# Will this change to a Trainium2 kernel pass its check?

The kernel runs 3 model parts in a row (pythia1b, helium, granmoe) on the 8 cores of one Trainium2 chip. It is written with Tile and Bass and kept as a source tree under src/, which a build step joins into one file. The check builds it, runs it in the instruction-level simulator with the race detector on, and compares the outputs with a reference. The source before the change passes.

## The change

~~~diff
--- a/src/granmoe/keys.py
+++ b/src/granmoe/keys.py
@@ -1,36 +1,24 @@
+from src.common import evacuate
 from src.common.names import P
 from src.common.order import wait
-from src.granmoe.config import PAIRS, RUN
-STEPS = (RUN + 1) // 2
+from src.granmoe.config import RUN
 def pair(k, s, i):
     nc, p = k.nc, k.gr
     bank = k.banks.next(s)
     wait(nc.tensor, bank.free)
-    for t in range(STEPS):
-        at = 64 * (RUN * i + 2 * t)
-        inst = nc.tensor.matmul(bank.f[:, P * t:P * (t + 1)], lhsT=p.keys[:, at:at + P], rhs=k.use(k.ident)[:], start=True, stop=True)
-    done = k.pe.up(inst)
-    marks = []
-    for odd, (engine, copy, count) in enumerate(((nc.vector, nc.vector.tensor_copy, k.dve), (nc.scalar, nc.scalar.copy, k.act))):
-        n = (RUN + 1 - odd) // 2
-        wait(engine, done)
+    for r in range(RUN):
+        at = 64 * (RUN * i + r)
         for d in range(2):
-            src = bank.f[64 * odd:64 * odd + 64, 0:P * n].rearrange("e (t d q) -> e t d q", d=2, q=64)[:, :, d]
-            dst = p.kt[64 * d:64 * d + 64, i, 64 * odd:64 * odd + P * n - 64]
-            if n > 1:
-                dst = p.kt[64 * d:64 * d + 64, i, 0:64 * RUN].rearrange("e (r q) -> e r q", q=64)[:, odd::2]
-            there = count.up(copy(out=dst, in_=src))
-        marks.append(there)
-        s.frees(there, p.kt)
-    bank.free = marks
+            half = slice(64 * d, 64 * d + 64)
+            inst = nc.tensor.matmul(bank.f[half, 64 * r:64 * r + 64], lhsT=p.keys[half, at:at + 64], rhs=k.use(k.ident)[half, half], start=True, stop=True)
+            done = k.pe.up(inst) if r == RUN - 1 else None
+    there = evacuate.copy(k, nc.scalar if i % 2 else nc.vector, bank, done, p.kt[:, i, 0:64 * RUN], bank.f[:, 0:64 * RUN])
     s.frees(done, p.keys)
-    return marks
+    s.frees(there, p.kt)
+    return there
 def pad(k, s):
-    p, memset = k.gr, k.nc.vector.memset
-    k.dve.up(memset(p.v[:, -64:], 0.0))
-    there = k.dve.up(memset(p.keys[:, -64:], 0.0))
-    s.frees(there, p.keys, p.v)
-    return there
+    there = k.dve.up(k.nc.vector.memset(k.gr.v[:, -64:], 0.0))
+    s.frees(there, k.gr.v)
 def pairs(k, s, which):
     return [pair(k, s, i) for i in which]
 
--- a/src/helium/down.py
+++ b/src/helium/down.py
@@ -1,4 +1,4 @@
-from src.common import matmul
+from src.common import evacuate, matmul
 from src.common.names import ALU, P
 from src.common.order import wait
 from src.helium.config import FF, LAST, ROWS
@@ -6,25 +6,25 @@
 def operands(k, d):
     p = k.he
     return [(p.w_down[f // 2][0:n, f % 2, d * P:(d + 1) * P], p.hid[f][0:n]) for f, n in enumerate(FF)]
-def add_residual(k, s, d, src, done, part, out, rows):
-    row = k.py.y[d % 2]
+def last_rows(k, s, d, src, done):
+    p, row = k.he, k.py.y[d % 2]
     wait(k.nc.vector, done)
-    there = k.dve.up(k.nc.vector.scalar_tensor_tensor(out=out, in0=row[:, d // 2, rows], scalar=0.125, in1=src[:, rows], op0=ALU.mult, op1=ALU.add))
-    s.frees(there, part, row)
+    there = k.dve.up(k.nc.vector.scalar_tensor_tensor(out=p.part24[:, d, :], in0=row[:, d // 2, LAST], scalar=0.125, in1=src[:, LAST], op0=ALU.mult, op1=ALU.add))
+    s.frees(there, p.part24, row)
     return there
-def finish(k, s, d, bank, src, done):
-    part = k.he.part[d // 8]
-    bank.free = add_residual(k, s, d, src, done, part, part[:, d % 8, :], slice(0, ROWS))
+def finish(k, s, d, engine, bank, src, *marks):
+    part = k.he.part[d % 2]
+    s.frees(evacuate.copy(k, engine, bank, list(marks), part[:, d // 2, :], src), part)
 def tiles(k, s, which):
-    p = k.he
-    for d in which:
+    p, nc = k.he, k.nc
+    for i, d in enumerate(which):
         bank = k.banks.next(s)
         done = matmul.group(k, bank, bank.f[:, 0:ROWS], operands(k, d))
-        finish(k, s, d, bank, bank.f[:, 0:ROWS], done)
+        finish(k, s, d, (nc.vector, nc.scalar)[i % 2], bank, bank.f[:, 0:ROWS], done)
     s.frees(done, *p.w_down, *p.hid)
     return done
 def grid(k, s):
-    p, made = k.he, matmul.Grid(k, s, 8, ROWS)
+    p, nc, made = k.he, k.nc, matmul.Grid(k, s, 8, ROWS)
     pairs, n, left = [operands(k, d) for d in range(8)], len(FF), []
     for c in range(n - ONE_BY_ONE):
         for d, both in enumerate(pairs):
@@ -34,12 +34,10 @@
             inst = made.add(d, *both[c], c == n - 1)
         if d % 2:
             done = k.pe.up(inst)
+            aside = [last_rows(k, s, e, made.out(e), done) for e in (d - 1, d)][1]
+            engine = (nc.vector, nc.scalar)[d // 2 % 2]
             for e in (d - 1, d):
-                add_residual(k, s, e, made.out(e), done, p.part24, p.part24[:, e, :], LAST)
-                left.append((k, s, e, made.bank(e), made.out(e), done))
-            finish(*left.pop(0))
-    for one in left:
-        finish(*one)
+                finish(k, s, e, engine, made.bank(e), made.out(e), done, aside)
     s.frees(done, *p.w_down, *p.hid)
     made.close()
 
--- a/src/helium/fold.py
+++ b/src/helium/fold.py
@@ -15,4 +15,7 @@
     s.frees(done, p.recv[j])
     s.frees(there, p.own[j])
     return there
+def arrived(k, s):
+    p = k.he
+    s.frees(k.pool.up(k.nc.gpsimd.tensor_copy(out=p.seen[:], in_=p.recv[1][0:1, 0, 0:16])), p.seen, p.recv[1])
 
--- a/src/helium/plan.py
+++ b/src/helium/plan.py
@@ -21,6 +21,7 @@
         self.part24 = a("hid", 2688, "h_part24", [P, 8, n], BF, (9, 10))
         self.recv24 = a("small", 11392, "h_recv24", [P, 8, n], BF, (0, 11))
         self.acc24 = a("early", 23040, "h_acc24", [P, 4, n], F32, (9, 10))
+        self.seen = a("const", 2016, "h_seen", [1, 16], BF, (10, 10))
         self.own24 = a("const", 1952, "h_own24", [P, n], BF, (0, 11))
         self.own = [a("small", 7680 + 384 * j, f"h_own{j}", [P, ROWS], BF, (10, 11)) for j in range(2)]
         self.rows = [a("mlp", 8192 + 512 * j, f"h_rows{j}", [96, 2, 1, P], BF, (10, 11)) for j in range(2)]
~~~

## Review

Nothing has been printed yet besides the change itself, which rewrites keys.py, down.py, fold.py and plan.py. Which files make up src/, so that the places, orders and waits touched by the change can be followed?

~~~text
$ wc -l src/*
    1 src/NAME
  206 src/build.py
   38 src/common/arena.py
   21 src/common/banks.py
   13 src/common/constants.py
   18 src/common/evacuate.py
   39 src/common/exchange.py
    8 src/common/fold.py
   22 src/common/kernel.py
   28 src/common/matmul.py
    9 src/common/names.py
   57 src/common/order.py
   15 src/common/rms.py
   34 src/common/rows.py
   31 src/common/setup.py
   23 src/common/softmax.py
   21 src/common/stream.py
    7 src/common/transpose.py
   36 src/common/vectors.py
    9 src/common/warm.py
    7 src/granmoe/config.py
   35 src/granmoe/keys.py
   19 src/granmoe/load.py
   48 src/granmoe/mix.py
   19 src/granmoe/norm.py
   36 src/granmoe/output.py
   33 src/granmoe/plan.py
   42 src/granmoe/project.py
   25 src/granmoe/rotation.py
   18 src/granmoe/scores.py
    5 src/helium/config.py
   44 src/helium/down.py
   17 src/helium/fold.py
   56 src/helium/gate.py
   10 src/helium/load.py
   33 src/helium/norm.py
   27 src/helium/plan.py
   15 src/main.py
   12 src/pythia1b/config.py
   42 src/pythia1b/down.py
   24 src/pythia1b/fold.py
   31 src/pythia1b/load.py
   31 src/pythia1b/mix.py
   77 src/pythia1b/norm.py
   54 src/pythia1b/plan.py
   90 src/pythia1b/project.py
   17 src/pythia1b/rotary.py
   29 src/pythia1b/scores.py
   30 src/pythia1b/tables.py
   55 src/pythia1b/up.py
  201 src/schedule.py
 1818 total
~~~

The listing gave the file names, with src/helium/plan.py at 27 lines. Where does the Helium plan place part and recv, and with which lifetimes?

~~~text
$ cat -n src/helium/plan.py | sed -n '1,27p'
1	from src.common.names import BF, F32, P
2	from src.helium.config import FF, LAST, ROWS, UNITS
3	class Plan:
4	    def __init__(self, k):
5	        a = k.arena.place
6	        self.w_gate = [a("early", 28160 * j, f"w_gate{j}", [P, 8, UNITS], BF, (3, 8)) for j in range(2)]
7	        self.w_up = [a("early", 28160 * j + 14080, f"h_w_up{j}", [P, 8, UNITS], BF, (3, 8)) for j in range(2)]
8	        self.w_down = [a("mlp", 8192 * (1 + i), f"h_w_down{i}", [P, 2, 2048], BF, (8, 9)) for i in range(3)]
9	        self.w_down.append(a("mlp", 32768, "h_w_down3", [P, 1, 2048], BF, (8, 9)))
10	        self.g = [a("early", 56320 + 768 * i, f"g{i}", [P, ROWS], F32, (8, 8)) for i in range(2)]
11	        self.u = [a("early", 57856 + 768 * i, f"u{i}", [P, ROWS], F32, (8, 8)) for i in range(2)]
12	        self.root = a("early", 59392, "root", [P, ROWS], F32, (8, 8))
13	        self.sq = [a("hm", 9216 + 1536 * i, f"sq{i}", [P, 4, ROWS], BF, (8, 8)) for i in range(2)]
14	        self.acc = [a("small", at, f"h_acc{i}", [P, 2, ROWS], F32, (8, 8)) for i, at in enumerate((9472, 1408))]
15	        self.sums = a("small", 11008, "h_sums", [P, ROWS], BF, (8, 8))
16	        self.h = [a("part", 3072 * j, f"h{j}", [P, 8, ROWS], BF, (8, 8)) for j in range(2)]
17	        self.hid = [a("hid", 384 * f, f"h_hid{f}", [P, ROWS], BF, (8, 9)) for f in range(len(FF))]
18	        self.part = [a("part", 3072 * j, f"h_part{j}", [P, 8, ROWS], BF, (9, 10)) for j in range(2)]
19	        self.recv = [a("late", 3072 * j, f"h_recv{j}", [P, 8, ROWS], BF, (9, 11)) for j in range(2)]
20	        n = LAST.stop - LAST.start
21	        self.part24 = a("hid", 2688, "h_part24", [P, 8, n], BF, (9, 10))
22	        self.recv24 = a("small", 11392, "h_recv24", [P, 8, n], BF, (0, 11))
23	        self.acc24 = a("early", 23040, "h_acc24", [P, 4, n], F32, (9, 10))
24	        self.own24 = a("const", 1952, "h_own24", [P, n], BF, (0, 11))
25	        self.own = [a("small", 7680 + 384 * j, f"h_own{j}", [P, ROWS], BF, (10, 11)) for j in range(2)]
26	        self.rows = [a("mlp", 8192 + 512 * j, f"h_rows{j}", [96, 2, 1, P], BF, (10, 11)) for j in range(2)]
27	        self.all_rows = [k.nc.dram_tensor(f"h_all_rows{j}", [96, 2, 8, P], BF) for j in range(2)]
~~~

The listing showed src/schedule.py at 201 lines. What are the steps from line 81 on, and where do the Helium down, fold and exchange calls lie in them?

~~~text
$ cat -n src/schedule.py | sed -n '81,160p'
81	    with Section(k) as s:
82	        down.tiles(k, s, LATE, ODD)
83	    k.x.scatter_parts(p.recv[LATE][1][:], p.part[LATE][1][:])
84	def late_exchange(k):
85	    p = k.py
86	    with Section(k) as s:
87	        first = up.product(k, s, EARLY, 0)
88	        fold.tile_on_dve(k, s, LATE, 0)
89	        up.finish(k, s, EARLY, 0, *first)
90	        up.tiles(k, s, EARLY, (1, 2))
91	        fold.tile_on_dve(k, s, LATE, 1)
92	        up.tiles(k, s, EARLY, (3, 4, 5))
93	    for j in range(2):
94	        k.x.gather_tiles(p.y[j][:], p.own[LATE][j][:])
95	def helium(k):
96	    nc, p = k.nc, k.py
97	    with Section(k) as s:
98	        more = [(k, s, EARLY, f, *up.product(k, s, EARLY, f)) for f in (6, 7)]
99	        done = more[1][-1]
100	        gains = helium_norm.gains(k, s, 0, range(2))
101	        for one in more:
102	            up.finish(*one)
103	        gains += helium_norm.gains(k, s, 0, range(2, 8))
104	        odd_weights(k, s, gains[0], done)
105	        nc.scalar.preload_act_table(ACT.Sqrt)
106	        wait(nc.scalar, done)
107	        totals = [helium_norm.squares(k, s, 0)]
108	        wait(nc.sync, keys.pad(k, s))
109	        k.stream.run(s, granmoe_load.cache(k, "k", 6) + granmoe_load.projections(k), 4)
110	        def odd_rows(_):
111	            gains.extend(helium_norm.gains(k, s, 1))
112	            totals.append(helium_norm.squares(k, s, 1, totals[0]))
113	        between = {6: lambda _: early_tile(k, s, 0),
114	                   7: odd_rows,
115	                   8: lambda _: early_tile(k, s, 1),
116	                   10: lambda _: rows.turn(k, s, p.own[LATE], (0, 1), p.rows[LATE], p.rows[LATE][:, :, 0]),
117	                   11: lambda _: early_tile(k, s, 2),
118	                   12: lambda _: totals.append(helium_norm.root(k, s, totals[1]))}
119	        made = gate.products(k, s, gains, between)
120	        gate.finish(k, s, made, totals[2])
121	    rows.send(k, p.late_rows, p.rows[LATE])
122	    with Section(k) as s:
123	        down.tiles(k, s, EARLY, EVEN[3:6], nc.scalar)
124	        helium_down.grid(k, s)
125	    k.x.scatter_parts(k.he.recv24[:], k.he.part24[:])
126	    k.x.scatter_parts(k.he.recv[0][:], k.he.part[0][:])
127	    with Section(k) as s:
128	        helium_down.tiles(k, s, range(8, 13))
129	        helium_fold.last_rows(k, s)
130	        helium_down.tiles(k, s, range(13, 16))
131	        output.zeros(k, s)
132	    k.x.send(k.gr.y1[:], k.he.own24[:], repeat="R p t -> S p R t")
133	    k.x.scatter_parts(k.he.recv[1][:], k.he.part[1][:])
134	def early_tile(k, s, j):
135	    wait(k.nc.tensor, k.mark["hid", EARLY, 7])
136	    down.tiles(k, s, EARLY, EVEN[j:j + 1], k.nc.scalar)
137	def odd_weights(k, s, here, up_done):
138	    wait(k.nc.sync, here)
139	    marks = k.stream.run(s, helium_load.gate_up(k, 1))
140	    for half in range(2):
141	        k.mark["weights", 8 + 4 * half] = marks[2 * half:2 * half + 2]
142	    wait(k.nc.sync, up_done)
143	    k.stream.run(s, helium_load.down(k) + granmoe_load.output(k))
144	def granmoe(k):
145	    p, he, out = k.py, k.he, k.outs
146	    scalar = k.nc.scalar
147	    with Section(k) as s:
148	        scalar.preload_act_table(ACT.Sqrt)
149	        down.tiles(k, s, EARLY, EVEN[6:], scalar)
150	    k.x.scatter_parts(p.recv[EARLY][0][:], p.part[EARLY][0][:])
151	    with Section(k) as s:
152	        turned = keys.pairs(k, s, range(6))
153	        down.tiles(k, s, EARLY, ODD[:1], scalar)
154	        h, squared = granmoe_norm.rows(k, s)
155	        wait(k.nc.sync, h)
156	        k.stream.run(s, granmoe_load.cache(k, "v"))
157	        root = granmoe_norm.root(k, s, squared)
158	        there = granmoe_project.emit(k, s, h, root)
159	        turned += keys.pairs(k, s, range(6, 12))
160	        new, marks = granmoe_project.turn(k, s, there)
~~~

The schedule showed that helium_down.grid precedes two scatter_parts, with part[0] scattered at line 126 before tiles 8-12, while the change sends column d to part[d % 2]. What does the pre-change down.py do in full, including ONE_BY_ONE and the end of grid?

~~~text
$ cat -n src/helium/down.py | sed -n '1,44p'
1	from src.common import matmul
2	from src.common.names import ALU, P
3	from src.common.order import wait
4	from src.helium.config import FF, LAST, ROWS
5	ONE_BY_ONE = 3
6	def operands(k, d):
7	    p = k.he
8	    return [(p.w_down[f // 2][0:n, f % 2, d * P:(d + 1) * P], p.hid[f][0:n]) for f, n in enumerate(FF)]
9	def add_residual(k, s, d, src, done, part, out, rows):
10	    row = k.py.y[d % 2]
11	    wait(k.nc.vector, done)
12	    there = k.dve.up(k.nc.vector.scalar_tensor_tensor(out=out, in0=row[:, d // 2, rows], scalar=0.125, in1=src[:, rows], op0=ALU.mult, op1=ALU.add))
13	    s.frees(there, part, row)
14	    return there
15	def finish(k, s, d, bank, src, done):
16	    part = k.he.part[d // 8]
17	    bank.free = add_residual(k, s, d, src, done, part, part[:, d % 8, :], slice(0, ROWS))
18	def tiles(k, s, which):
19	    p = k.he
20	    for d in which:
21	        bank = k.banks.next(s)
22	        done = matmul.group(k, bank, bank.f[:, 0:ROWS], operands(k, d))
23	        finish(k, s, d, bank, bank.f[:, 0:ROWS], done)
24	    s.frees(done, *p.w_down, *p.hid)
25	    return done
26	def grid(k, s):
27	    p, made = k.he, matmul.Grid(k, s, 8, ROWS)
28	    pairs, n, left = [operands(k, d) for d in range(8)], len(FF), []
29	    for c in range(n - ONE_BY_ONE):
30	        for d, both in enumerate(pairs):
31	            made.add(d, *both[c])
32	    for d, both in enumerate(pairs):
33	        for c in range(n - ONE_BY_ONE, n):
34	            inst = made.add(d, *both[c], c == n - 1)
35	        if d % 2:
36	            done = k.pe.up(inst)
37	            for e in (d - 1, d):
38	                add_residual(k, s, e, made.out(e), done, p.part24, p.part24[:, e, :], LAST)
39	                left.append((k, s, e, made.bank(e), made.out(e), done))
40	            finish(*left.pop(0))
41	    for one in left:
42	        finish(*one)
43	    s.frees(done, *p.w_down, *p.hid)
44	    made.close()
~~~

The part lines decide much: the change fills part[0][:, d // 2] only for even d, while grid covers d 0-7 and schedule line 126 scatters all of part[0]; hazards: unwritten columns 4-7, a lost 0.125 residual, keys pad. Which engine and mark does evacuate.copy use, what does it return, and what does it do to bank.free?

~~~text
$ cat -n src/common/evacuate.py | sed -n '1,18p'
1	from src.common.names import ALU
2	from src.common.order import wait
3	def copy(k, engine, bank, ready, out, in_):
4	    wait(engine, ready)
5	    if engine is k.nc.scalar:
6	        bank.free = k.act.up(engine.copy(out=out, in_=in_))
7	    else:
8	        bank.free = k.dve.up(engine.tensor_copy(out=out, in_=in_))
9	    return bank.free
10	def add_tensor(k, bank, ready, out, in_, other, column=None):
11	    nc = k.nc
12	    wait(nc.vector, ready)
13	    if column is None:
14	        inst = nc.vector.tensor_tensor(out=out, in0=in_, in1=other, op=ALU.add)
15	    else:
16	        inst = nc.vector.scalar_tensor_tensor(out=out, in0=in_, scalar=column, in1=other, op0=ALU.add, op1=ALU.add)
17	    bank.free = k.dve.up(inst)
18	    return bank.free
~~~

The scatter of part[0] goes through Exchange. How does scatter_parts treat the source and the receivers?

~~~text
$ cat -n src/common/exchange.py | sed -n '1,39p'
1	from concourse import bass
2	from concourse.replica_groups import get_cc_xor_peer_info
3	from src.common.names import CORES, ENG
4	ALL = [list(range(CORES))]
5	ARMS = 128
6	class Exchange:
7	    def __init__(self, k, targets, slots):
8	        self.k = k
9	        self.guard = k.tc.collective(replica_groups=ALL, shared_outs=targets, sems=slots)
10	        self.cc = self.guard.__enter__()
11	        self.slot = 0
12	    def close(self):
13	        self.guard.__exit__(None, None, None)
14	    def send(self, dst, src, **pattern):
15	        sem = self.cc.sems[self.slot]
16	        self.slot += 1
17	        inc = self.cc.remote_dma_broadcast_einops(dst, src, remote_sem=sem, **pattern)
18	        self.cc.wait_inc(sem, inc, acquire=[dst])
19	    def scatter_parts(self, dst, src):
20	        self.send(dst, src, rearrange="R p S t -> S p R t")
21	    def gather_tiles(self, dst, src):
22	        self.send(dst, src, repeat="R p t -> S p R t")
23	    def send_home(self, whole, pairs):
24	        sem = self.cc.sems[self.slot]
25	        self.slot += 1
26	        for arm in self.k.tc.SwitchCoreId([ENG.Pool], n=ARMS):
27	            rank = arm.logical % CORES
28	            if rank:
29	                peer = get_cc_xor_peer_info(arm.logical, rank)
30	                to = dict(rid=peer.peer_routing_id, pnc=peer.peer_pid, write_sem=sem.sem)
31	                pieces = [([bass.Src(src)], [bass.Dst(dst, **to)]) for dst, src in pairs(rank)]
32	                self.cc.remote_dma_fused([bass.RemoteDMATransfer(dma_engine_mask=peer.peer_dma_mask, pieces=pieces)])
33	            else:
34	                masks = (get_cc_xor_peer_info(arm.logical + r, r).peer_dma_mask for r in range(1, CORES))
35	                self.cc.wait_inc(sem, sum(mask.bit_count() for mask in masks), acquire=whole)
36	    def at_home(self, *engines):
37	        for arm in self.k.tc.SwitchCoreId(engines, n=ARMS):
38	            if arm.logical % CORES == 0:
39	                yield
~~~

The exchange lines show that scatter_parts hands the whole source to the collective's remote DMA. Do the libraries hold a check on unwritten or foreign bytes in SBUF, and under which names?

~~~text
$ grep -rnE 'uninit|unwritten|never written|stale|not written|poison|before it (is|was) written' lib/concourse
(library or docs, not printed)
~~~

The grep in lib pointed to timeline_sim.py line 176, an option check_uninitialized_reads that is on by default. What does it and its neighbours say of bytes that are unwritten or another tensor's?

~~~text
$ grep -rnE 'check_uninitialized|uninitialized|uninitialised|another tensor|other tensor'"'"'s' lib/concourse
(library or docs, not printed)
~~~

The pads question is open. How does granmoe_load, called at schedule lines 109 and 156, fill keys and v, and does the load reach the last 64 columns?

~~~text
$ cat -n src/granmoe/load.py | sed -n '1,19p'
1	from src.common.names import P
2	from src.granmoe.config import PAIRS, RUN
3	def tiles(ap):
4	    return ap.rearrange("(k p) n -> p k n", p=P)
5	def angles(k):
6	    t = k.gr.angle_row
7	    return [(t, t[:, 32 * i:32 * i + 32], k.ins[name][0:1, :]) for i, name in enumerate(("granmoe_cos", "granmoe_sin"))]
8	def projections(k):
9	    p = k.gr
10	    return [(p.w_q, p.w_q[:], tiles(k.ins["granmoe_w_q"][:, :])),
11	            (p.w_kv, p.w_kv[:, :, 0:64], tiles(k.ins["granmoe_w_k"][:, :])),
12	            (p.w_kv, p.w_kv[:, :, 64:128], tiles(k.ins["granmoe_w_v"][:, :]))]
13	def cache(k, which, n=3):
14	    t = k.gr.keys if which == "k" else k.gr.v
15	    src = k.ins[f"granmoe_{which}_past"][:, 0, :, :].rearrange("(i d) (q r) e -> (d q) i (r e)", d=2, r=RUN)
16	    dst = t[:, 0:PAIRS * RUN * 64].rearrange("p (i n) -> p i n", i=PAIRS)
17	    return [(t, dst[:, i:i + n], src[:, i:i + n]) for i in range(0, PAIRS, n)]
18	def output(k):
19	    return [(k.gr.w_o, k.gr.w_o[:], k.ins["granmoe_w_o"][:, :])]
~~~

The grep pointed to bass_interp_rust.pyi 453-465: what does the uninitialized check cover?

~~~text
$ cat -n lib/concourse/bass_interp_rust.pyi | sed -n '445,480p'
(library or docs, not printed)
~~~

ShadowMemory's comment says that a read of unwritten bytes, or bytes last written through another tensor, raises by default. The Helium plan places h[j] in part at 3072 * j with lifetime (8, 8). Which columns of h[0] do norm.py's lines write, so what do the bytes of part[0]'s columns 4-7 hold before grid?

~~~text
$ cat -n src/helium/norm.py | sed -n '1,33p'
1	from src.common import rms, setup
2	from src.common.names import ACT, ALU
3	from src.common.order import wait
4	from src.helium.config import EPS, K, ROWS
5	def gains(k, s, j, which=range(8)):
6	    nc, p = k.nc, k.he
7	    marks = [k.dve.up(nc.vector.tensor_scalar_mul(p.h[j][:, r, :], k.py.y[j][:, r, :], k.col("helium_g_m", 2 * r + j))) for r in which]
8	    s.frees(marks[-1], k.py.y[j])
9	    return marks
10	def squares(k, s, j, total=None):
11	    nc, p = k.nc, k.he
12	    for c in range(2 * j, 2 * j + 2):
13	        r = 4 * (c % 2)
14	        sq, acc = p.sq[c % 2], p.acc[min(c, 1)]
15	        wait(nc.scalar, k.mark.get(("sq", c % 2)))
16	        there = k.act.up(nc.scalar.activation(out=sq[:], in_=k.py.y[j][:, r:r + 4, :], func=ACT.Square))
17	        s.frees(there, k.py.y[j])
18	        wait(nc.vector, there, total)
19	        k.mark["sq", c % 2] = total = k.dve.up(nc.vector.tensor_tensor(out=acc[:], in0=sq[:, 0:2, :], in1=sq[:, 2:4, :], op=ALU.add))
20	        if c:
21	            total = k.dve.up(nc.vector.tensor_tensor(out=p.acc[0][:], in0=p.acc[0][:], in1=acc[:], op=ALU.add), after=total)
22	    if j:
23	        total = k.dve.up(nc.vector.tensor_tensor(out=p.sums[:], in0=p.acc[0][:, 0, :], in1=p.acc[0][:, 1, :], op=ALU.add), after=total)
24	        s.frees(total, *p.sq, *p.acc)
25	    return total
26	def root(k, s, total):
27	    p = k.he
28	    bank = k.banks.next(s)
29	    done = rms.add_squares(k, bank.f[:, 0:ROWS], [p.sums[:]], True, True, bank.free, total)
30	    s.frees(done, p.sums)
31	    there = rms.inverse_root(k, bank, done, bank.f[:, 0:ROWS], p.root[:], 128 * K, setup.eps_column(k, EPS), ACT.Silu)
32	    s.frees(there, p.root)
33	    return there
~~~

norm.py line 7 writes h[0] over r 0-7. For the pads question, cache fills up to PAIRS * RUN * 64. What does granmoe config give for PAIRS and RUN, which set the keys columns that pair reads?

~~~text
$ cat -n src/granmoe/config.py | sed -n '1,7p'
1	ROWS, K = 24, 8
2	PAIRS = 12
3	OLD, KEYS = 320, 321
4	RUN = 5
5	EPS = 1e-6
6	SCALE = 0.125
7	RESIDUAL = 0.22
~~~

Keys columns from 64 * 60 on are now unwritten, and cache fills up to PAIRS * RUN * 64. Which failure comes from scattering part[0] after only four of its columns are written?

## Verdict

1. down.py's finish changes the slot from part[d // 8][:, d % 8] to part[d % 2][:, d // 2]; schedule.py is unchanged.
2. Before, grid (d 0-7) filled part[0] columns 0-7 ahead of the scatter at schedule.py line 126. Now it writes columns 0-3 of part[0] and 0-3 of part[1]. Columns 4-7 of part[0] come from d 8, 10, 12, 14, in tiles at lines 128 and 130, after that scatter.
3. Line 126 hands over part[0][:] whole. Columns 4-7 are bytes of region part where helium/norm.py line 7 wrote h[0], placed at the same offset with the same shape. ShadowMemory's comment says that, with its check on (the default), a read of bytes last written through another tensor raises. That remote DMA sources pass through it is likely, not read; otherwise wrong values would follow, also because finish no longer adds 0.125 * y.
4. Closed: the new matmuls in pair read up to column 64 * 60, which cache loads, so the lost keys pad is not read there. evacuate.copy waits for done and aside before it sets bank.free.
5. The scatter of part[0] weighs most: bad read.

Forecast: bad read.

## The check

~~~text
tile_stack_pythia1b_helium_granmoe.py: 49 modules, 1652 lines
E   concourse.bass_interp.WorkerFailure: Worker process crashed during simulation: 1 (exit code 1), 2 (exit code 1), 3 (exit code 1), 4 (exit code 1), 5 (exit code 1), 6 (exit code 1), 7 (exit code 1), 8 (exit code 1)
E   Worker 1 raised RuntimeError: Attempt to read data for sbuf tensor timed_kernel/h_part0_222 (id: 135) accessed memory that's potentially conflicting with
E     - timed_kernel/h0_213 (debug: Some(OpDebugInfo(OpDebugInfoData { op_name: None, tensorizer_id: None, filename: Some("tile_stack_pythia1b_helium_granmoe.py"), lineno: Some(91), bass_funcname: Some("common_arena__Arena.place"), kernel_name: Some("test_tile_stack_pythia1b_helium_granmoe:timed_kernel"), 
E    [len(self.mem_ids) = 175]
E   caused by RuntimeError: in instruction I-2359: OpDebugInfo(OpDebugInfoData { op_name: None, tensorizer_id: None, filename: Some("tile_stack_pythia1b_helium_granmoe.py"), lineno: Some(30), bass_funcname: Some("common_exchange__Exchange.send"), kernel_name: Some("test_tile_stack_pythia1b_helium_granmoe:timed_kernel"), 
E   (The other workers' errors are in this exception's `raised`, and on stderr.)
1 failed
~~~

## Finding the cause

The run answered the question: I-2359, a send, reads h_part0 bytes last written through h0. Besides that, finish lost the 0.125 * y residual. Which lifetimes do y, own and rows of Pythia have, in case the residual must be added after the fold?

~~~text
$ cat -n src/pythia1b/plan.py | sed -n '10,54p'
10	        self.xt = a("early", 36864, "xt", [P, K, ROWS], BF, (1, 2))
11	        self.ha = a("early", 49152, "ha", [P, K, ROWS + 2], BF, (1, 2))
12	        self.hm = a("hm", 0, "hm", [P, K, ROWS + 2], BF, (1, 6))
13	        self.w_o = a("mlp", 0, "w_o", [P, 2, 2048], BF, (0, 10))
14	        self.w_up = [a("mlp", 8192 * (1 + i), f"w_up{i}", [P, 4, 1024], BF, (0, 6)) for i in range(4)]
15	        self.w_down = [a("mlp", 8192 * (5 + i), f"w_down{i}", [P, 2, 2048], BF, (0, 10)) for i in range(4)]
16	        self.stats = a("att", 14208, "stats", [P, 2, 4, 6], F32, (1, 2))
17	        self.sums = a("att", 14400, "sums", [P, 2], F32, (1, 2))
18	        self.junk = a("att", 5376, "junk", [P, 2048], BF, (1, 1))
19	        self.mv = a("att", 14496, "mv", [P, 2, 3], F32, (1, 2))
20	        self.var = a("att", 14528, "var", [P, 2, 2], F32, (1, 2))
21	        self.split = a("att", 14560, "split", [P, 2, 2, 3], BF, (1, 2))
22	        self.mean = a("part", 6144, "mean_bc", [P, ROWS], F32, (2, 8))
23	        self.root = a("part", 7680, "root_bc", [P, ROWS], F32, (2, 8))
24	        self.tmp = [a("part", 9216 + 1536 * i, f"tmp{i}", [P, ROWS], F32, (2, 2)) for i in range(2)]
25	        self.pre = [a("part", 9216 + 768 * i, f"pre{i}", [P, HALF], F32, (3, 8)) for i in range(4)]
26	        self.folded = a("const", 1632, "folded", [P, 14, 2], F32, (2, 6))
27	        self.up_bias = a("const", 1760, "up_bias", [P, FF_TILES, 2], F32, (2, 6))
28	        self.soft = a("const", 1536, "soft", [Q, 4, 4], F32, (3, 4))
29	        self.bias = a("const", 1600, "bias_od", [P, 2], F32, (0, 11))
30	        self.xc = a("att", 2304, "xc", [P, 3, 256], BF, (1, 6))
31	        self.angle_rows = a("att", 1536, "angle_rows", [Q, 2, P], BF, (0, 1))
32	        self.angles = a("part", 2048, "angles", [Q, 4, 4, 32], BF, (0, 2))
33	        self.xct = a("att", 0, "xct", [P, 2, ROWS], BF, (0, 11))
34	        self.cos = a("att", 3840, "cos", [64, ROWS], BF, (0, 2))
35	        self.sin = a("att", 4608, "sin", [64, ROWS], BF, (0, 2))
36	        self.k = a("att", 5376, "k", [P, 2, ROWS], BF, (2, 4))
37	        self.q = a("att", 6912, "q", [P, 2, ROWS], BF, (2, 4))
38	        self.v = a("att", 8448, "v", [P, 3, 256], BF, (2, 4))
39	        self.vt = a("part", 0, "vt", [P, 2, ROWS], BF, (2, 4))
40	        self.turn = a("att", 9984, "turn", [64, 2, ROWS], F32, (2, 2))
41	        self.p = [a("att", 9984 + 768 * i, f"p{i}", [Q, ROWS], BF, (3, 4)) for i in range(4)]
42	        self.pt = [a("att", 3840, "pt_early", [P, 2, HALF], BF, (4, 4)), a("att", 13056, "pt_late", [P, 3, HALF], BF, (4, 4))]
43	        self.mix = [a("att", 1536, "mix_early", [P, 2, HALF], BF, (4, 10)), a("att", 4608, "mix_late", [P, 2, HALF], BF, (4, 5))]
44	        self.hid = [[a("hid", 3072 * (1 - h) + 384 * f, f"hid{h}{f}", [P, HALF], BF, (4, 5) if h else (6, 10)) for f in range(FF_TILES)] for h in range(2)]
45	        self.part = [[a("part", at + 3072 * j, f"part{h}{j}", [P, 8, HALF], BF, life) for j in range(2)] for h, (at, life) in enumerate(((6144, (8.5, 11)), (0, (5, 6))))]
46	        self.recv = [None, [a("late", 3072 * j, f"recv1{j}", [P, 8, HALF], BF, (0, 6)) for j in range(2)]]
47	        self.recv[0] = [a(*at, f"recv0{j}", [P, 8, HALF], BF, life) for j, (at, life) in enumerate(((("att", 2304), (7, 11)), (("mlp", 24576), (10, 11))))]
48	        self.y = [a("late", 6144 + 3072 * j, f"y{j}", [P, 8, HALF], BF, (0, 10)) for j in range(2)]
49	        self.own = [[a("small", 6144 + 768 * (1 - h) + 384 * j, f"own{h}{j}", [P, HALF], BF, (5, 11)) for j in range(2)] for h in range(2)]
50	        self.seen = a("const", 1824, "seen", [1, 16], BF, (0, 1))
51	        self.acc = [a("early", 29824, "acc0", [P, 4, HALF], F32, (10, 10)), a("early", 56320, "acc1", [P, 4, HALF], F32, (6, 6))]
52	        self.first_rows = [a(*at, f"first_rows{t}", [Q, 8, P], BF, (10, 11)) for t, at in enumerate((("mlp", 38912), ("small", 384)))]
53	        self.rows = [a("mlp", 20480, "rows01", [Q, 2, 8, P], BF, (10, 11)), a("small", 8448, "rows1", [Q, 2, 1, 256], BF, (6, 11))]
54	        self.late_rows = k.nc.dram_tensor("late_rows", [Q, 2, 8, 256], BF)
~~~

The message names h_part0 against h0 inside Exchange.send. How do rows.turn, send, both and store order the columns of he.rows and all_rows into out[1]?

~~~text
$ cat -n src/common/rows.py | sed -n '1,34p'
1	from src.common import evacuate, transpose
2	from src.common.names import P
3	Q = 96
4	def turn_one(k, s, own, tensors, *marks):
5	    bank = k.banks.next(s)
6	    done = transpose.into(k, bank, [(bank.b[0:Q, P * t:P * (t + 1)], own[:, Q * t:Q * (t + 1)]) for t in range(2)], P, *marks)
7	    for t, rows in enumerate(tensors):
8	        s.frees(evacuate.copy(k, k.nc.vector, bank, done, rows[:, 0], bank.b[0:Q, P * t:P * (t + 1)]), rows)
9	    s.frees(done, own)
10	def send_one(k, tensors):
11	    k.x.send_home([rows[:] for rows in tensors], lambda r: [(rows[:, r], rows[:, 0]) for rows in tensors])
12	def turn(k, s, own, which, rows, out, *marks):
13	    nc, n = k.nc, len(which)
14	    bank = k.banks.next(s)
15	    pairs = [(bank.b[0:Q, P * (n * t + i):P * (n * t + i + 1)], own[j][:, Q * t:Q * (t + 1)]) for t in range(2) for i, j in enumerate(which)]
16	    done = transpose.into(k, bank, pairs, P, *marks)
17	    src = bank.b[0:Q, 0:2 * P * n].rearrange("p (t f) -> p t f", t=2)
18	    there = evacuate.copy(k, nc.vector, bank, done, out, src)
19	    s.frees(done, *(own[j] for j in which))
20	    s.frees(there, rows)
21	def send(k, dst, src):
22	    k.x.send_home([dst[:, :, :, :]], lambda r: [(dst[:, t, r, :], src[:, t, 0, :]) for t in range(2)])
23	def store(k, engines, stores):
24	    for _ in k.x.at_home(*engines):
25	        for queue, rows, out in stores:
26	            if len(rows.shape) == 3 and len(out.shape) == 2:
27	                out = out.rearrange("(t p) n -> p t n", p=Q)
28	            queue.dma_start(out=out, in_=rows)
29	def both(queue, own, rows, out):
30	    n = own.shape[-1]
31	    return [(queue, own[:, :, 0], out[:, 0:n]), (queue, rows[:, :, 1:8].rearrange("p t r f -> p t (r f)"), out[:, n:8 * n])]
32	def half(queue, tensors, out, j):
33	    tiles = out.rearrange("(t p) (r j f) -> t p r j f", p=Q, j=2, f=P)
34	    return [(queue, rows, tiles[t, :, :, j]) for t, rows in enumerate(tensors)]
~~~

The message names the send of h_part0. Where does Pythia's fold add its residual, and through which evacuation helper and tensors?

~~~text
$ cat -n src/pythia1b/fold.py | sed -n '1,24p'
1	from src.common import evacuate, fold
2	from src.common.names import ALU
3	from src.common.order import wait
4	from src.pythia1b.config import HALF, columns
5	def tile_on_dve(k, s, half, j):
6	    nc, p = k.nc, k.py
7	    recv, out, acc = p.recv[half][j], p.own[half][j], p.acc[half]
8	    wait(k.nc.vector, k.mark.get("acc"))
9	    done, m = fold.parts_on_dve(k, acc, recv)
10	    m = k.dve.up(nc.vector.tensor_tensor(out=acc[:, 0, :], in0=acc[:, 0, :], in1=acc[:, 1, :], op=ALU.add), after=m)
11	    there = k.dve.up(nc.vector.scalar_tensor_tensor(out=out[:], in0=acc[:, 0, :], scalar=p.bias[:, j:j + 1], in1=p.xct[:, j, columns(half)], op0=ALU.add, op1=ALU.add), after=m)
12	    k.mark["acc"] = there
13	    s.frees(done, recv)
14	    s.frees(there, out, acc, p.bias, p.xct)
15	    return there
16	def tile(k, s, half, j):
17	    p = k.py
18	    bank = k.banks.next(s)
19	    recv, out = p.recv[half][j], p.own[half][j]
20	    done = fold.parts(k, bank, bank.f[:, 0:HALF], [recv[:, r, :] for r in range(8)])
21	    there = evacuate.add_tensor(k, bank, done, out[:], bank.f[:, 0:HALF], p.xct[:, j, columns(half)], p.bias[:, j:j + 1])
22	    s.frees(done, recv)
23	    s.frees(there, out, p.bias, p.xct)
24	    return there
~~~

The changed down.py now stands in src/. Do its finish, tiles and grid read exactly as the change printed them, so that a patch can copy whole lines?

~~~text
$ cat -n src/helium/down.py | sed -n '1,42p'
1	from src.common import evacuate, matmul
2	from src.common.names import ALU, P
3	from src.common.order import wait
4	from src.helium.config import FF, LAST, ROWS
5	ONE_BY_ONE = 3
6	def operands(k, d):
7	    p = k.he
8	    return [(p.w_down[f // 2][0:n, f % 2, d * P:(d + 1) * P], p.hid[f][0:n]) for f, n in enumerate(FF)]
9	def last_rows(k, s, d, src, done):
10	    p, row = k.he, k.py.y[d % 2]
11	    wait(k.nc.vector, done)
12	    there = k.dve.up(k.nc.vector.scalar_tensor_tensor(out=p.part24[:, d, :], in0=row[:, d // 2, LAST], scalar=0.125, in1=src[:, LAST], op0=ALU.mult, op1=ALU.add))
13	    s.frees(there, p.part24, row)
14	    return there
15	def finish(k, s, d, engine, bank, src, *marks):
16	    part = k.he.part[d % 2]
17	    s.frees(evacuate.copy(k, engine, bank, list(marks), part[:, d // 2, :], src), part)
18	def tiles(k, s, which):
19	    p, nc = k.he, k.nc
20	    for i, d in enumerate(which):
21	        bank = k.banks.next(s)
22	        done = matmul.group(k, bank, bank.f[:, 0:ROWS], operands(k, d))
23	        finish(k, s, d, (nc.vector, nc.scalar)[i % 2], bank, bank.f[:, 0:ROWS], done)
24	    s.frees(done, *p.w_down, *p.hid)
25	    return done
26	def grid(k, s):
27	    p, nc, made = k.he, k.nc, matmul.Grid(k, s, 8, ROWS)
28	    pairs, n, left = [operands(k, d) for d in range(8)], len(FF), []
29	    for c in range(n - ONE_BY_ONE):
30	        for d, both in enumerate(pairs):
31	            made.add(d, *both[c])
32	    for d, both in enumerate(pairs):
33	        for c in range(n - ONE_BY_ONE, n):
34	            inst = made.add(d, *both[c], c == n - 1)
35	        if d % 2:
36	            done = k.pe.up(inst)
37	            aside = [last_rows(k, s, e, made.out(e), done) for e in (d - 1, d)][1]
38	            engine = (nc.vector, nc.scalar)[d // 2 % 2]
39	            for e in (d - 1, d):
40	                finish(k, s, e, engine, made.bank(e), made.out(e), done, aside)
41	    s.frees(done, *p.w_down, *p.hid)
42	    made.close()
~~~

The schedule was outside the printed change. Which lines of the present schedule.py in src/ name the Helium down, the Helium scatters, he.rows, arrived, and own?

~~~text
$ grep -rnE 'helium_down|helium_fold|scatter_parts|he\.rows|all_rows|own\[|\.own\b|arrived' src
src/schedule.py:9:from src.helium import down as helium_down, fold as helium_fold, gate, load as helium_load, norm as helium_norm
src/schedule.py:24:        k.x = Exchange(k, [t[:] for t in targets] + [t[:, :, :, :] for t in (k.py.late_rows, *k.he.all_rows)], 18)
src/schedule.py:80:    k.x.scatter_parts(p.recv[LATE][0][:], p.part[LATE][0][:])
src/schedule.py:83:    k.x.scatter_parts(p.recv[LATE][1][:], p.part[LATE][1][:])
src/schedule.py:94:        k.x.gather_tiles(p.y[j][:], p.own[LATE][j][:])
src/schedule.py:116:                   10: lambda _: rows.turn(k, s, p.own[LATE], (0, 1), p.rows[LATE], p.rows[LATE][:, :, 0]),
src/schedule.py:124:        helium_down.grid(k, s)
src/schedule.py:125:    k.x.scatter_parts(k.he.recv24[:], k.he.part24[:])
src/schedule.py:126:    k.x.scatter_parts(k.he.recv[0][:], k.he.part[0][:])
src/schedule.py:128:        helium_down.tiles(k, s, range(8, 13))
src/schedule.py:129:        helium_fold.last_rows(k, s)
src/schedule.py:130:        helium_down.tiles(k, s, range(13, 16))
src/schedule.py:133:    k.x.scatter_parts(k.he.recv[1][:], k.he.part[1][:])
src/schedule.py:150:    k.x.scatter_parts(p.recv[EARLY][0][:], p.part[EARLY][0][:])
src/schedule.py:161:        folded = helium_fold.tile(k, s, 0)
src/schedule.py:162:        rows.turn(k, s, he.own, (0,), he.rows[0], he.rows[0][:, :, 0], folded)
src/schedule.py:163:    rows.send(k, he.all_rows[0], he.rows[0])
src/schedule.py:168:        folded = helium_fold.tile(k, s, 1)
src/schedule.py:169:        rows.turn(k, s, he.own, (1,), he.rows[1], he.rows[1][:, :, 0], folded)
src/schedule.py:172:    rows.send(k, he.all_rows[1], he.rows[1])
src/schedule.py:175:        rows.turn_one(k, s, p.own[EARLY][0], p.first_rows, early)
src/schedule.py:178:    k.x.scatter_parts(p.recv[EARLY][1][:], p.part[EARLY][1][:])
src/schedule.py:180:                            *(one for j in range(2) for one in rows.both(k.nc.sync, he.rows[j], he.all_rows[j], out[1][:, 1024 * j:1024 * j + 1024]))])
src/schedule.py:187:        rows.turn(k, s, p.own[EARLY], (1,), p.rows[EARLY], p.rows[EARLY][:, :, 0], folded)
src/common/rows.py:6:    done = transpose.into(k, bank, [(bank.b[0:Q, P * t:P * (t + 1)], own[:, Q * t:Q * (t + 1)]) for t in range(2)], P, *marks)
src/common/rows.py:15:    pairs = [(bank.b[0:Q, P * (n * t + i):P * (n * t + i + 1)], own[j][:, Q * t:Q * (t + 1)]) for t in range(2) for i, j in enumerate(which)]
src/common/rows.py:19:    s.frees(done, *(own[j] for j in which))
src/common/rows.py:31:    return [(queue, own[:, :, 0], out[:, 0:n]), (queue, rows[:, :, 1:8].rearrange("p t r f -> p t (r f)"), out[:, n:8 * n])]
src/common/exchange.py:19:    def scatter_parts(self, dst, src):
src/pythia1b/down.py:9:    return pairs + [(p.w_down[f // 2][:, f % 2, cols], p.hid[half][f][:]) for f in range(FF_TILES)]
src/pythia1b/plan.py:49:        self.own = [[a("small", 6144 + 768 * (1 - h) + 384 * j, f"own{h}{j}", [P, HALF], BF, (5, 11)) for j in range(2)] for h in range(2)]
src/pythia1b/fold.py:7:    recv, out, acc = p.recv[half][j], p.own[half][j], p.acc[half]
src/pythia1b/fold.py:19:    recv, out = p.recv[half][j], p.own[half][j]
src/build.py:67:        self.own = bound(n for n in self.tree.body if n not in self.drop)
src/build.py:71:        if name in self.own:
src/build.py:93:            if not local(n.id) and (n.id in self.own or n.id in self.names):
src/build.py:110:        if isinstance(n, (ast.FunctionDef, ast.AsyncFunctionDef, ast.ClassDef)) and not local(n.name) and n.name in self.own:
src/helium/down.py:8:    return [(p.w_down[f // 2][0:n, f % 2, d * P:(d + 1) * P], p.hid[f][0:n]) for f, n in enumerate(FF)]
src/helium/plan.py:26:        self.own = [a("small", 7680 + 384 * j, f"h_own{j}", [P, ROWS], BF, (10, 11)) for j in range(2)]
src/helium/plan.py:28:        self.all_rows = [k.nc.dram_tensor(f"h_all_rows{j}", [96, 2, 8, P], BF) for j in range(2)]
(45 lines in all)
~~~

Adding 0.125 * y as one more matmul needs a scaled identity instead. How does k.use guard constants in a section?

~~~text
$ cat -n src/common/kernel.py | sed -n '1,22p'
1	from src.common import setup
2	from src.common.arena import Arena
3	from src.common.banks import Banks
4	from src.common.order import Count
5	from src.common.stream import Stream
6	class Kernel:
7	    def __init__(self, tc, ins, outs):
8	        self.tc, self.nc, self.ins, self.outs = tc, tc.nc, ins, outs
9	        self.arena = Arena(tc.nc)
10	        self.banks = Banks(tc.nc)
11	        self.pe, self.act, self.dve, self.pool = (Count(tc, n) for n in ("pe", "act", "dve", "pool"))
12	        self.stream = Stream(self)
13	        self.small = [Count(tc, f"small{i}") for i in range(6)]
14	        self.counts = [self.pe, self.act, self.dve, self.pool, *self.small, *self.stream.lanes]
15	        self.mark = {}
16	        self.section = None
17	    def col(self, name, i):
18	        return setup.column(self, name, i)
19	    def use(self, constant):
20	        if self.section is not None:
21	            self.section.constants[constant.name] = constant
22	        return constant
~~~

The schedule calls granmoe_mix.halves(k) at line 77, outside any section. How does halves build its constant there, as a pattern for a scaled identity?

~~~text
$ cat -n src/granmoe/mix.py | sed -n '1,48p'
1	from src.common.names import ALU, P
2	from src.common.order import wait
3	from src.granmoe.config import OLD, PAIRS, ROWS, RUN
4	N = 2 * ROWS
5	def halves(k):
6	    t = k.gr.halves
7	    k.nc.gpsimd.memset(t[:], 0.0)
8	    for d in range(2):
9	        k.nc.gpsimd.memset(t[64 * d:64 * d + 64].rearrange("p (i d g) -> p i d g", d=2, g=2)[:, :, d], 1.0)
10	def turn(k, s, there):
11	    nc, p = k.nc, k.gr
12	    bank = k.banks.next(s)
13	    wait(nc.tensor, bank.free, there)
14	    for r in range(RUN):
15	        for d in range(2):
16	            nc.tensor.matmul(bank.f[64 * d:64 * d + 64, N * r:N * (r + 1)], lhsT=p.p[:, 64 * r:64 * r + 64], rhs=p.diagonal[:], start=True, stop=True)
17	    at = N * RUN
18	    done = k.pe.up(nc.tensor.matmul(bank.f[0:ROWS, at:at + N], lhsT=p.p[:, OLD:].to_broadcast([N, ROWS]), rhs=p.diagonal[:], start=True, stop=True))
19	    wait(nc.vector, done)
20	    mask = p.halves[:].unsqueeze(1).to_broadcast([P, RUN, N])
21	    k.dve.up(nc.vector.tensor_tensor(out=p.pt[:], in0=bank.f[:, 0:at].rearrange("p (r n) -> p r n", n=N), in1=mask, op=ALU.mult))
22	    own = k.use(k.ident)[0:ROWS, 0:ROWS].unsqueeze(2).to_broadcast([ROWS, ROWS, 2])
23	    pair = lambda t: t.rearrange("b (c g) -> b c g", g=2)
24	    bank.free = there = k.dve.up(nc.vector.tensor_tensor(out=pair(p.fresh[:]), in0=pair(bank.f[0:ROWS, at:at + N]), in1=own, op=ALU.mult))
25	    s.frees(done, p.p, p.diagonal)
26	    s.frees(there, p.pt, p.fresh, p.halves)
27	    return there
28	def values(k, s, there):
29	    nc, p = k.nc, k.gr
30	    bank = k.banks.next(s)
31	    wait(nc.tensor, bank.free, there)
32	    for i in range(PAIRS):
33	        for o in range(0, RUN, 2):
34	            n, at = min(2, RUN - o), 64 * (RUN * i + o)
35	            nc.tensor.matmul(bank.f[:, 8 * i:8 * i + 4 * n], lhsT=p.v[:, at:at + P], rhs=p.pt[:, o:o + n, 4 * i:4 * i + 4], start=i + o == 0, stop=False, skip_group_check=True)
36	    out = bank.f[:, 0:8 * PAIRS].rearrange("e (i o n) -> e i o n", o=2, n=4)[:, :, 0]
37	    done = k.pe.up(nc.tensor.matmul(out, lhsT=p.vn[:], rhs=p.fresh[:].rearrange("b (i n) -> b i n", n=4), start=False, stop=True, skip_group_check=True))
38	    marks = []
39	    for o, (engine, copy, count) in enumerate(((nc.vector, nc.vector.tensor_copy, k.dve), (nc.scalar, nc.scalar.copy, k.act))):
40	        wait(engine, done)
41	        for g in range(2):
42	            src = bank.f[64 * o:64 * o + 64, 0:8 * PAIRS].rearrange("e (i o d g) -> e i o d g", o=2, d=2, g=2)[:, :, o, :, g]
43	            there = count.up(copy(out=p.mix[64 * g:64 * g + 64, o].rearrange("e (i d) -> e i d", d=2), in_=src))
44	        marks.append(there)
45	        s.frees(there, p.mix)
46	    bank.free = marks
47	    s.frees(done, p.pt, p.v, p.fresh, p.vn)
48	    return marks
~~~

setup.early calls constants.identity with no mark of its own. How does constants.py write the identity, with which engine and fill value?

~~~text
$ cat -n src/common/constants.py | sed -n '1,13p'
1	from src.common.names import ALU
2	def identity(nc, t):
3	    nc.gpsimd.memset(t, 1.0)
4	    n = t.shape[1]
5	    nc.gpsimd.affine_select(out=t, in_=t, pattern=[[-1, n]], compare_op=ALU.is_equal, fill=0.0, base=0, channel_multiplier=1)
6	def causal_mask(nc, t, rows):
7	    nc.gpsimd.memset(t, 0.0)
8	    nc.gpsimd.affine_select(out=t, in_=t, pattern=[[-1, 2 * rows]], compare_op=ALU.is_ge, fill=-(2.0**100), base=0, channel_multiplier=1)
9	def swap_matrix(nc, t, half):
10	    nc.gpsimd.memset(t, 0.0)
11	    n = t.shape[1]
12	    nc.gpsimd.affine_select(out=t, in_=t, pattern=[[-1, n]], compare_op=ALU.not_equal, fill=-1.0, base=-half, channel_multiplier=1)
13	    nc.gpsimd.affine_select(out=t, in_=t, pattern=[[-1, n]], compare_op=ALU.not_equal, fill=1.0, base=half, channel_multiplier=1)
~~~

The lines showed that k.use records a constant for its section, that halves is written bare on gpsimd, and that identity is a memset and an affine_select on gpsimd. Does the run pass with columns back in d // 8 order and the residual added in the PSUM sum?

The message names a send in Exchange.send that reads h_part0 where h0 was the last writer. The change's finish line, part = k.he.part[d % 2] with slot d // 2, makes grid (d 0-7) fill columns 0-3 of both parts. schedule.py line 126 then scatters part[0] whole; its columns 4-7 are due from d 8, 10, 12 and 14 in lines 128 and 130, so they still hold h[0] from helium/norm.py line 7. rows.both at line 180 also expects d // 8 order. The same change dropped 0.125 * y from finish; schedule.py and fold.tile do not add it back, so curing the order alone would leave wrong values. A matmul with an identity of 0.125 puts it into the bank, so that the copies can stay on both engines.

~~~diff
--- a/src/common/constants.py
+++ b/src/common/constants.py
@@ -1,6 +1,6 @@
 from src.common.names import ALU
-def identity(nc, t):
-    nc.gpsimd.memset(t, 1.0)
+def identity(nc, t, value=1.0):
+    nc.gpsimd.memset(t, value)
     n = t.shape[1]
     nc.gpsimd.affine_select(out=t, in_=t, pattern=[[-1, n]], compare_op=ALU.is_equal, fill=0.0, base=0, channel_multiplier=1)
 def causal_mask(nc, t, rows):
--- a/src/helium/down.py
+++ b/src/helium/down.py
@@ -1,31 +1,33 @@
 from src.common import evacuate, matmul
-from src.common.names import ALU, P
+from src.common.names import P
 from src.common.order import wait
 from src.helium.config import FF, LAST, ROWS
 ONE_BY_ONE = 3
 def operands(k, d):
     p = k.he
-    return [(p.w_down[f // 2][0:n, f % 2, d * P:(d + 1) * P], p.hid[f][0:n]) for f, n in enumerate(FF)]
+    residual = (k.use(p.eighth)[:], k.py.y[d % 2][:, d // 2, :])
+    return [residual] + [(p.w_down[f // 2][0:n, f % 2, d * P:(d + 1) * P], p.hid[f][0:n]) for f, n in enumerate(FF)]
 def last_rows(k, s, d, src, done):
-    p, row = k.he, k.py.y[d % 2]
+    p = k.he
     wait(k.nc.vector, done)
-    there = k.dve.up(k.nc.vector.scalar_tensor_tensor(out=p.part24[:, d, :], in0=row[:, d // 2, LAST], scalar=0.125, in1=src[:, LAST], op0=ALU.mult, op1=ALU.add))
-    s.frees(there, p.part24, row)
+    there = k.dve.up(k.nc.vector.tensor_copy(out=p.part24[:, d, :], in_=src[:, LAST]))
+    s.frees(there, p.part24)
     return there
 def finish(k, s, d, engine, bank, src, *marks):
-    part = k.he.part[d % 2]
-    s.frees(evacuate.copy(k, engine, bank, list(marks), part[:, d // 2, :], src), part)
+    part = k.he.part[d // 8]
+    s.frees(evacuate.copy(k, engine, bank, list(marks), part[:, d % 8, :], src), part)
 def tiles(k, s, which):
     p, nc = k.he, k.nc
     for i, d in enumerate(which):
         bank = k.banks.next(s)
         done = matmul.group(k, bank, bank.f[:, 0:ROWS], operands(k, d))
         finish(k, s, d, (nc.vector, nc.scalar)[i % 2], bank, bank.f[:, 0:ROWS], done)
-    s.frees(done, *p.w_down, *p.hid)
+    s.frees(done, *p.w_down, *p.hid, *k.py.y)
     return done
 def grid(k, s):
     p, nc, made = k.he, k.nc, matmul.Grid(k, s, 8, ROWS)
-    pairs, n, left = [operands(k, d) for d in range(8)], len(FF), []
+    pairs = [operands(k, d) for d in range(8)]
+    n = len(pairs[0])
     for c in range(n - ONE_BY_ONE):
         for d, both in enumerate(pairs):
             made.add(d, *both[c])
@@ -38,6 +40,6 @@
             engine = (nc.vector, nc.scalar)[d // 2 % 2]
             for e in (d - 1, d):
                 finish(k, s, e, engine, made.bank(e), made.out(e), done, aside)
-    s.frees(done, *p.w_down, *p.hid)
+    s.frees(done, *p.w_down, *p.hid, *k.py.y)
     made.close()
 
--- a/src/helium/plan.py
+++ b/src/helium/plan.py
@@ -23,6 +23,7 @@
         self.acc24 = a("early", 23040, "h_acc24", [P, 4, n], F32, (9, 10))
         self.seen = a("const", 2016, "h_seen", [1, 16], BF, (10, 10))
         self.own24 = a("const", 1952, "h_own24", [P, n], BF, (0, 11))
+        self.eighth = a("const", 2016, "h_eighth", [P, P], BF, (5, 9))
         self.own = [a("small", 7680 + 384 * j, f"h_own{j}", [P, ROWS], BF, (10, 11)) for j in range(2)]
         self.rows = [a("mlp", 8192 + 512 * j, f"h_rows{j}", [96, 2, 1, P], BF, (10, 11)) for j in range(2)]
         self.all_rows = [k.nc.dram_tensor(f"h_all_rows{j}", [96, 2, 8, P], BF) for j in range(2)]
--- a/src/schedule.py
+++ b/src/schedule.py
@@ -1,4 +1,4 @@
-from src.common import rows, setup, warm
+from src.common import constants, rows, setup, warm
 from src.common.exchange import Exchange
 from src.common.kernel import Kernel
 from src.common.names import ACT, ENG
@@ -75,6 +75,7 @@
         rotation.spread(k, s)
     rotation.emit(k)
     granmoe_mix.halves(k)
+    constants.identity(k.nc, k.he.eighth[:], 0.125)
     with Section(k) as s:
         down.grid(k, s, LATE, EVEN)
     k.x.scatter_parts(p.recv[LATE][0][:], p.part[LATE][0][:])
~~~

The check likely passes: grid fills all eight columns of part[0] before line 126, and each part sum carries 0.125 * y from the matmul. If it fails, the likeliest reason is a later read check on the unpadded last 64 columns of keys at schedule.py's keepalive_nop.

~~~text
tile_stack_pythia1b_helium_granmoe.py: 49 modules, 1656 lines
Relative error of output 0 in the simulator: 3.685e-03
Relative error of output 1 in the simulator: 4.546e-03
Relative error of output 2 in the simulator: 4.597e-03
1 passed
~~~

## Why

In src/helium/down.py the change's finish stored column d in part[d % 2], slot d // 2, so grid, with d 0-7, filled slots 0-3 of each part. The unchanged src/schedule.py then scattered part[0] whole, before tiles ran d 8-15. Slots 4-7 still held h[0], written in src/helium/norm.py. The failing run bears this out: its message names a read of h_part0 in Exchange.send, potentially conflicting with h0.

finish had also dropped 0.125 * y. The passing patch restored both the d // 8 order and the residual, so the runs do not isolate what the lost residual alone would have done.

Where grid wrote all eight slots of part[0] before its scatter, in the source before the change and in the version that passed, the check held; where it wrote four, the send failed.

Read before the verdict: src/helium/plan.py:1-27, src/schedule.py:81-160, src/helium/down.py:1-44, src/common/evacuate.py:1-18, src/common/exchange.py:1-39, src/granmoe/load.py:1-19, lib/concourse/bass_interp_rust.pyi:445-480, src/helium/norm.py:1-33, src/granmoe/config.py:1-7.
